# Will this change to a Trainium2 kernel pass its check?

The kernel runs 3 model parts in a row (tinystar, lstm, stablelm) on the 8 cores of one Trainium2 chip. It is written with Tile and Bass and kept as a source tree under src/, which a build step joins into one file. The check builds it, runs it in the instruction-level simulator with the race detector on, and compares the outputs with a reference. The source before the change passes.

## The change

~~~diff
--- a/src/common/norm.py
+++ b/src/common/norm.py
@@ -1,3 +1,4 @@
+from contextlib import nullcontext
 from src.common.types import P, Act, Alu
 def stats(s, chunks, p, eps):
     for i, x in enumerate(chunks):
@@ -10,8 +11,9 @@
     s.dve.wait_self()
     s.dve.mark(nc.vector.tensor_scalar(p.rstd[:], p.mv[:, 1:2], eps, None, Alu.add))
     s.done(s.dve, p.st, p.mv, p.rstd)
-def power(lanes, c, p):
-    lanes.nc.gpsimd.tensor_tensor(p.rstd[:], p.rstd[:], c.minus_half[:], Alu.pow)
+def power(lanes, c, p, send=None):
+    with lanes.tc.issue_after(send.ins) if send is not None else nullcontext():
+        lanes.nc.gpsimd.tensor_tensor(p.rstd[:], p.rstd[:], c.minus_half[:], Alu.pow)
 def centre(s, out, x, p):
     return s.dve.mark(s.lanes.nc.vector.tensor_scalar(out, x, p.mv[:, 0:1], p.rstd[:, 0:1], Alu.subtract, Alu.mult))
 def turn(s, c, bank, ps, tiles, ready):
--- a/src/duet.py
+++ b/src/duet.py
@@ -62,7 +62,7 @@
         for n, (pieces, sends) in enumerate(zip(self.pieces(), self.sends())):
             steps.run(lanes, arena, c, ls, n, self.exchange, self.turn(3), pieces, sends)
             if n == 3:
-                norm.power(lanes, c, sl)
+                norm.power(lanes, c, sl, self.exchange.cc.last_trigger)
         outputs.tokens(self.exchange, ls)
         with Section(lanes, "last_rows") as s:
             self.qkv(2)(s)
~~~

## Review

The diff makes norm.power in src/duet.py issue after self.exchange.cc.last_trigger by way of lanes.tc.issue_after. This look asks where last_trigger, issue_after and norm.power occur in src/, and which lines set the trigger.

~~~text
$ grep -rnE 'last_trigger|issue_after|norm\.power|power\(|\.cc\b' src
src/duet.py:65:                norm.power(lanes, c, sl)
src/tinystar/project.py:54:    norm.power(lanes, c, p)
src/tinystar/ffn.py:54:    norm.power(lanes, c, p)
src/common/norm.py:13:def power(lanes, c, p):
src/common/exchange.py:7:        self.cc = self.open.__enter__()
src/common/exchange.py:11:            assert self.used == len(self.cc.sems), f"{self.used} sends"
src/common/exchange.py:14:        sem = self.cc.sems[self.used]
src/common/exchange.py:16:        inc = self.cc.remote_dma_broadcast_einops(every, mine, remote_sem=sem, repeat=pattern)
src/common/exchange.py:17:        self.cc.wait_inc(sem, inc, acquire=[every])
~~~

The grep found power called at src/duet.py:65, src/tinystar/project.py:54 and src/tinystar/ffn.py:54; last_trigger and issue_after occur nowhere in src/, so they belong to a library. This look, from the hunk in src/duet.py, asks what comes before and after line 65 and which sends the loop makes.

~~~text
$ cat -n src/duet.py | sed -n '20,80p'
20	        return lambda s: s.give(("inputs", n // 2), s.dve, cell.by_step(s, s.dve, self.ls, n // 2, n % 2))
21	    def own_inputs(self, i):
22	        def piece(s):
23	            s.sp.wait(s.dve, s.dve.n)
24	            project.own_columns(s, self.c, self.ls, i, self.own[i])
25	        return piece
26	    def project(self, i):
27	        return lambda s: project.pair(s, self.arena, self.c, self.ls, i, 7)
28	    def first_rows(self, s):
29	        project.first_rows(s, self.arena, self.c, self.ls, 6)
30	    def statistics(self, s):
31	        heads.statistics(s, self.sl)
32	        load.own_input(s, self.c, self.sl, self.own[4])
33	    def turned(self, s):
34	        heads.turned(s, self.arena, self.c, self.sl)
35	    def qkv(self, part):
36	        return lambda s: heads.project(s, self.arena, self.c, self.sl, part)
37	    def spread(self, s):
38	        n = heads.rotate(s, self.sl)
39	        heads.spread(s, self.arena, self.c, self.sl, n)
40	    def pieces(self):
41	        low, high = (0, 1), (2, 3)
42	        return (
43	            (self.pump(2), self.second_drive, self.own_inputs(0), self.by_step(2), self.by_step(3), self.drive(1, low), self.turn(1)),
44	            (self.pump(2), self.own_inputs(1), self.drive(1, high), self.turn(3)),
45	            (self.pump(2), self.project(0), self.first_rows, self.by_step(4), self.turn(3)),
46	            (self.pump(2), self.by_step(5), self.own_inputs(2), self.drive(2, low), self.drive(2, high), self.statistics, self.turn(1)),
47	            (self.pump(2), self.turned, self.by_step(6), self.turn(3)),
48	            (self.pump(2), self.by_step(7), self.own_inputs(3), self.drive(3, low), self.drive(3, high), self.turn(1)),
49	            (self.pump(2), self.qkv(0), self.project(1), self.turn(2)),
50	            (self.pump(2), self.qkv(1), self.project(2), self.turn(2)),
51	        )
52	    def sends(self):
53	        ls, sl, gather = self.ls, self.sl, self.exchange.gather
54	        inputs = lambda n: lambda: start.send_inputs(ls, self.exchange, n)
55	        rows = lambda i: lambda: self.outputs.rows(self.exchange, ls, i)
56	        return ((inputs(4),), (inputs(5),), (lambda: gather(sl.x[:], ls.first[:]), inputs(6)), (inputs(7),), (rows(0),), (), (rows(1),), (rows(2),))
57	    def run(self, x, outputs):
58	        self.outputs = outputs
59	        lanes, arena, c, ls, sl = self.lanes, self.arena, self.c, self.ls, self.sl
60	        start.turned(lanes, arena, c, ls, x, self.exchange)
61	        start.start_state(lanes, arena, c, ls)
62	        for n, (pieces, sends) in enumerate(zip(self.pieces(), self.sends())):
63	            steps.run(lanes, arena, c, ls, n, self.exchange, self.turn(3), pieces, sends)
64	            if n == 3:
65	                norm.power(lanes, c, sl)
66	        outputs.tokens(self.exchange, ls)
67	        with Section(lanes, "last_rows") as s:
68	            self.qkv(2)(s)
69	            self.stream.pump(s, len(self.stream.loads) - self.stream.sent)
70	            self.keys.turn(s, 32 - self.keys.next)
71	            self.spread(s)
72	            self.project(3)(s)
73	        outputs.rows(self.exchange, ls, 3)
74	        outputs.store(0)
75	        with Section(lanes, "decode") as s:
76	            d = attend.Decode(s, arena, c, sl)
77	            d.prepare()
78	            for g in range(4):
79	                d.scores(g)
80	            for g in range(4):
~~~

The first grep showed that last_trigger and issue_after are not defined in src/. This look, from those two names in the diff, asks where lib/concourse defines and uses them.

~~~text
$ grep -rnE 'last_trigger|issue_after' lib/concourse
(library or docs, not printed)
~~~

The src/duet.py lines showed that power follows step 3, whose pieces include statistics and whose sends include inputs(7). The library search pointed to lib/concourse/tile.py, lines 638, 976-1008 and 1707-1825. Open hazards: an ordering cycle or block assertion, a Pool queue block, and a lost wait on sl.rstd. This look asks what issue_after asserts and adds.

~~~text
$ cat -n lib/concourse/tile.py | sed -n '1700,1779p'
(library or docs, not printed)
~~~

Lines 1706-1724 answered: issue_after asserts that the instruction is in the current basic block and, for plain instructions that the block traces on that instruction's engine (a collective's ready signalling aside), adds issue order with no wait for it to finish. The search also pointed to lines 976-1008 and 1105 of lib/concourse/tile.py. This look asks which instruction becomes last_trigger, and on which engine its queue runs.

~~~text
$ cat -n lib/concourse/tile.py | sed -n '966,1045p'
(library or docs, not printed)
~~~

Lines 989-1008 answered: last_trigger is the remote-DMA trigger issued through nc.gpsimd, the engine that also runs power. Whether the trigger of inputs(7) stands in the current block is open. This look, from self.cc in src/common/exchange.py, asks how that file sends and waits, and whether anything guards its receive buffers.

~~~text
$ grep -rnE . src/common/exchange.py
1:from src.common.types import GROUPS
2:class Exchange:
3:    def __init__(self, tc, sems, buffers):
4:        self.tc, self.used = tc, 0
5:        self.open = tc.collective(replica_groups=GROUPS, shared_outs=buffers, sems=sems)
6:    def __enter__(self):
7:        self.cc = self.open.__enter__()
8:        return self
9:    def __exit__(self, *args):
10:        if args[0] is None:
11:            assert self.used == len(self.cc.sems), f"{self.used} sends"
12:        return self.open.__exit__(*args)
13:    def gather(self, every, mine, pattern="R p f -> S p R f"):
14:        sem = self.cc.sems[self.used]
15:        self.used += 1
16:        inc = self.cc.remote_dma_broadcast_einops(every, mine, remote_sem=sem, repeat=pattern)
17:        self.cc.wait_inc(sem, inc, acquire=[every])
~~~

Lines 13-17 answered: each gather takes its own semaphore in turn, sends, then calls wait_inc with the receive buffer in acquire. It did not show where in the step the send is traced. This look, from the steps.run call at src/duet.py:63, asks where the sends, the sections and the step's waits are placed, and in which block.

~~~text
$ cat -n src/lstm/steps.py | sed -n '1,60p'
1	from src.common.order import Section
2	from src.lstm import cell
3	def run(lanes, arena, c, p, n, exchange, wait, pieces, after):
4	    i, t = divmod(n, 2)
5	    with Section(lanes, f"step{n}") as s:
6	        if n == 0:
7	            state = p.h0t
8	            first, ready = cell.back(s, arena, p, 0, 0, state)
9	            wait(s)
10	            ready, _ = (cell.by_step(s, s.dve, p, 0, k) for k in range(2))
11	            s.pe.wait(s.dve, ready)
12	            cell.drive(s, arena, c, p, 0, range(4), (0,))
13	            first = ready = s.pe.n
14	            s.done(s.pe, state)
15	        else:
16	            state = p.state[(n - 1) // 2]
17	            first, ready = cell.back(s, arena, p, i, t, state[:, (n - 1) % 2])
18	            s.hand(s.pe, state)
19	        cell.advance(s, arena, p, i, t, ready)
20	        s.sp.wait(s.pe, first)
21	        for piece in pieces:
22	            piece(s)
23	    exchange.gather(p.state[i][:, t], p.send[t][:])
24	    for piece in after:
25	        piece()
~~~

Lines 3-25 answered: the section closes at line 22, the state gather is at line 23 and the later sends at 24-25, so after step 3 the last trigger should belong to inputs(7). The reader of rstd is open. This look, from heads.statistics and heads.turned in src/duet.py, asks how sl.rstd is released and taken back.

~~~text
$ cat -n src/stablelm/heads.py | sed -n '1,50p'
1	from src.common import norm
2	from src.common.types import P, Act, Alu, Axis
3	from src.stablelm.config import BATCH, E, EPS, GROUPS, HALF, HEADS, KT, OWN, PER, ROT
4	def halves(p):
5	    x = p.x[:].rearrange("b r n -> b (r n)")
6	    return [x[:, h * 512:(h + 1) * 512] for h in range(2)]
7	def statistics(s, p):
8	    norm.stats(s, halves(p), p, EPS)
9	    s.done(s.dve, p.x)
10	def turned(s, arena, c, p):
11	    ready = [norm.centre(s, p.xn[:, h * 512:(h + 1) * 512], x, p) for h, x in enumerate(halves(p))]
12	    s.done(s.dve, p.mv, p.rstd, p.xn, p.x)
13	    for h, lane in enumerate((s.dve, s.act)):
14	        ps = arena.bank16(6 + h)
15	        n = norm.turn(s, c, 6 + h, ps, [p.xn[:, k * P:(k + 1) * P] for k in range(4 * h, 4 * h + 4)], ready[h])
16	        lane.wait(s.pe, n)
17	        for k in (*range(4 * h, 4 * h + 4), *range(8 + 4 * h, 12 + 4 * h)):
18	            i = k % 4
19	            norm.scale(s, lane, p.ht[:, k, :], ps[:, i * P:(i + 1) * P], p.vec[:, k:k + 1], p.vec[:, KT + k:KT + k + 1])
20	        s.give(6 + h, lane)
21	        s.done(lane, p.ht, p.vec, arena.pairs[3])
22	    s.done(s.pe, p.xn, c.ident, arena.pairs[3])
23	def project(s, arena, c, p, n):
24	    nc = s.lanes.nc
25	    bank, cols = 6 + n % 2, slice(n * OWN, (n + 1) * OWN)
26	    s.claim(s.pe, bank)
27	    ps = arena.bank(bank)[:, 0:OWN]
28	    for k in range(KT):
29	        nc.tensor.matmul(ps, lhsT=p.ht[:, k, :], rhs=p.w[n][:, k, :], start=k == 0, stop=False)
30	    k = s.pe.mark(nc.tensor.matmul(ps, lhsT=c.ones[:, 0:P], rhs=p.bias[:, cols], start=False, stop=True))
31	    s.give(p.w[n].name, s.pe, k)
32	    lane, do = (s.dve, nc.vector.tensor_copy) if n % 2 else (s.act, nc.scalar.copy)
33	    lane.wait(s.pe, k)
34	    s.give(bank, lane, lane.mark(do(p.qkv[:, cols], ps)))
35	    s.done(s.pe, p.ht, p.w[n], p.bias, c.ones, arena.pairs[3])
36	    s.done(lane, p.qkv, arena.pairs[3])
37	def rotate(s, p):
38	    nc = s.lanes.nc
39	    x = p.qkv[:, 0:2 * OWN].rearrange("p (h t r) -> p h t r", h=2 * HEADS, r=ROT)[:, :, 0:2, :]
40	    a, b = (p.rot[:, i, :].rearrange("p (h t r) -> p h t r", t=2, r=ROT) for i in range(2))
41	    s.dve.mark(nc.vector.tensor_tensor(a, x, p.cs[:, 0:2, :].unsqueeze(1).to_broadcast([P, 2 * HEADS, 2, ROT]), Alu.mult))
42	    for t in range(2):
43	        one = p.cs[:, 2 + t:3 + t, :].to_broadcast([P, 2 * HEADS, ROT])
44	        s.dve.mark(nc.vector.tensor_tensor(b[:, :, t, :], x[:, :, 1 - t, :], one, Alu.mult))
45	    s.dve.wait_self()
46	    n = s.dve.mark(nc.vector.tensor_tensor(x, a, b, Alu.add))
47	    s.dve.wait_self()
48	    q, k = p.qkv[:, 0:OWN], p.qkv[:, OWN:2 * OWN]
49	    s.dve.mark(nc.vector.tensor_tensor(k, q, k, Alu.mult))
50	    s.dve.wait_self()
~~~

Lines 10-12 answered: in step 4 DVE centres with rstd through norm.centre and releases it at line 12, yet no wait on Pool shows there. Thus the wait must come from the section itself, if anywhere. This look, from the Section import in src/lstm/steps.py, asks how src/common/order.py enters, hands and releases tiles.

~~~text
$ grep -rnE . src/common/order.py
1:class Lane:
2:    def __init__(self, engine, sem):
3:        self.engine, self.sem, self.n, self.seen = engine, sem, 0, {}
4:    def mark(self, inst, by=1):
5:        inst.then_inc(self.sem, by)
6:        self.n += by
7:        return self.n
8:    def wait(self, other, n):
9:        if n > self.seen.get(other, 0):
10:            self.engine.wait_ge(other.sem, n)
11:            self.seen[other] = n
12:    def wait_self(self):
13:        self.wait(self, self.n)
14:class Lanes:
15:    def __init__(self, tc):
16:        nc = tc.nc
17:        self.tc, self.nc = tc, nc
18:        self.pe = Lane(nc.tensor, tc.alloc_semaphore("lane_pe"))
19:        self.act = Lane(nc.scalar, tc.alloc_semaphore("lane_act"))
20:        self.dve = Lane(nc.vector, tc.alloc_semaphore("lane_dve"))
21:        self.pool = Lane(nc.gpsimd, tc.alloc_semaphore("lane_pool"))
22:        self.sp = Lane(nc.sync, None)
23:        self.dmas = []
24:    def dma(self, name):
25:        lane = Lane(None, self.tc.alloc_semaphore(name))
26:        self.dmas.append(lane)
27:        return lane
28:class Section:
29:    def __init__(self, lanes, name):
30:        self.lanes, self.name, self.keys, self.credits, self.arrivals = lanes, name, {}, {}, {}
31:        self.ends, self.hands = {}, []
32:        self.pe, self.act, self.dve, self.pool, self.sp = lanes.pe, lanes.act, lanes.dve, lanes.pool, lanes.sp
33:    def _all(self):
34:        return [self.pe, self.act, self.dve, self.pool, self.sp, *self.lanes.dmas]
35:    def __enter__(self):
36:        for lane in self._all():
37:            lane.n, lane.seen = 0, {}
38:        self.guard = self.lanes.tc.tile_critical(name=self.name, done=self.keys)
39:        self.guard.__enter__()
40:        return self
(67 lines in all)
~~~

Lines 35-40 answered in part: a section is a tile_critical whose lane counts restart, with releases passed as done=self.keys. The remaining lines of src/common/order.py, 41-67, are named by that total. This look asks how hand and done work, what happens at the section's exit, and whether rstd waits on Pool at entry.

~~~text
$ cat -n src/common/order.py | sed -n '41,67p'
41	    def done(self, lane, *tensors):
42	        self.ends.setdefault(lane, {}).update((t.name, t) for t in tensors)
43	    def hand(self, lane, *tensors, skip=0):
44	        self.hands.append((lane, lane.n + skip, tensors))
45	    def give(self, what, lane, n=None):
46	        self.credits.setdefault(what, []).append((lane, lane.n if n is None else n))
47	    def claim(self, lane, *what):
48	        for one in what:
49	            for other, n in self.credits.pop(one, ()):
50	                lane.wait(other, n)
51	    def arrived(self, lane, tensor):
52	        for dma, n in self.arrivals.get(tensor.name, ()):
53	            lane.wait(dma, n)
54	    def load(self, lane, out, in_, *tensors, engine=None, run=None):
55	        cap = {"max_dma_last_dim": run} if run else {}
56	        n = lane.mark((engine or self.lanes.nc.sync).dma_start(out=out, in_=in_, **cap), 16)
57	        if tensors:
58	            self.done(lane, *tensors)
59	        return n
60	    def __exit__(self, *args):
61	        if args[0] is None:
62	            for lane, n, tensors in self.hands:
63	                self.keys.setdefault((lane.sem, min(n, lane.n)), []).extend(t[:] for t in tensors)
64	            for lane in self._all():
65	                if lane.n:
66	                    self.keys.setdefault((lane.sem, lane.n), []).extend(t[:] for t in self.ends.get(lane, {}).values())
67	        return self.guard.__exit__(*args)
~~~

Lines 60-67 answered: exit files each lane's done tensors under its count; no wait on rstd is written there, so whether Tile adds a wait for rstd is still open. This look, from send_inputs, rstd and minus_half in the lines read, asks which send inputs(7) makes, from what source, and where rstd and the constant are placed.

~~~text
$ grep -rnE 'gather\(|def send_inputs|\brstd\b|minus_half|\.state\b|\.send\b|state=|send=|tile_critical|\.xs\b|Exchange\(' src
src/duet.py:56:        return ((inputs(4),), (inputs(5),), (lambda: gather(sl.x[:], ls.first[:]), inputs(6)), (inputs(7),), (rows(0),), (), (rows(1),), (rows(2),))
src/duet.py:95:            self.exchange.gather(sl.mixall[half][:].rearrange("p r u b -> p r (u b)"), sl.mixt[half][:].rearrange("p u b -> p (u b)"))
src/duet.py:98:        self.exchange.gather(sl.y2all[:], sl.y2[:])
src/outputs.py:12:        exchange.gather(self.y0[:, :, :], ls.y0[:])
src/outputs.py:14:        exchange.gather(self.y1[i][:, :, :], ls.y1[i][:].rearrange("b t u -> b (t u)"))
src/tinystar/layers.py:7:        exchange.gather(p.kvall[l][:], p.kv[:])
src/tinystar/project.py:65:        s.done(s.dve, p.ht, p.rstd)
src/tinystar/plan.py:22:        self.rstd = act.take("ts_rstd", [P, 1], F32)
src/schedule.py:41:    buffers = [*(t[:] for t in (*ts.kvall, *ls.xt, *ls.state, sl.x, *sl.mixall, sl.y2all)), *outputs.buffers()]
src/schedule.py:43:    with Exchange(tc, SENDS, buffers) as exchange:
src/common/norm.py:11:    s.dve.mark(nc.vector.tensor_scalar(p.rstd[:], p.mv[:, 1:2], eps, None, Alu.add))
src/common/norm.py:12:    s.done(s.dve, p.st, p.mv, p.rstd)
src/common/norm.py:14:    lanes.nc.gpsimd.tensor_tensor(p.rstd[:], p.rstd[:], c.minus_half[:], Alu.pow)
src/common/norm.py:16:    return s.dve.mark(s.lanes.nc.vector.tensor_scalar(out, x, p.mv[:, 0:1], p.rstd[:, 0:1], Alu.subtract, Alu.mult))
src/common/order.py:38:        self.guard = self.lanes.tc.tile_critical(name=self.name, done=self.keys)
src/common/consts.py:11:        self.minus_half = region.take("minus_half", [P, 1], F32)
src/common/consts.py:26:            n = s.dve.mark(nc.vector.memset(self.minus_half[:], -0.5))
src/common/consts.py:28:            s.act.mark(nc.scalar.activation(self.spark[:], self.minus_half[:], Act.Exp))
src/common/consts.py:29:            s.done(s.act, self.spark, self.minus_half)
src/common/consts.py:33:            s.done(s.dve, self.ident, self.ones, self.minus_half, ident32)
src/common/exchange.py:13:    def gather(self, every, mine, pattern="R p f -> S p R f"):
src/lstm/start.py:29:def send_inputs(p, exchange, n):
src/lstm/start.py:30:    exchange.gather(p.xt[n][:], p.xsend[:, n].rearrange("p f b -> p (f b)"))
src/lstm/project.py:5:    src = p.xs[i][:, :, bass.ds(c.pid % FT, 1), :].rearrange("p t f b -> p t (f b)")
src/lstm/project.py:6:    s.load(lane, p.xown[:, 2 * i:2 * i + 2, :], src, p.xown, p.xs[i])
src/lstm/project.py:12:        last = nc.tensor.matmul(ps, lhsT=p.w_own[:, k, :], rhs=p.state[i][:, :, k, :], start=k == 0, stop=k == KT - 1)
src/lstm/project.py:24:    s.done(s.pe, p.w_own, p.state[i], p.yt, c.ident, arena.pairs[bank // 2])
src/lstm/cell.py:13:    n = lane.mark(do(p.xs[i][:, t].rearrange("p f (b r) -> p f b r", r=8), view))
src/lstm/cell.py:14:    s.done(lane, p.xs[i], src)
src/lstm/cell.py:22:            nc.tensor.matmul(out, lhsT=p.w_in[:, k, q * P:(q + 1) * P], rhs=p.xs[i][:, steps[0]:steps[-1] + 1, k, :], start=i > 0 and q % 2 == 0 and k == 0, stop=False,
src/lstm/cell.py:27:    s.done(s.pe, p.w_in, p.b_in, p.xs[i], c.ones, arena.pairs[i % 2])
src/lstm/cell.py:58:    s.dve.mark(nc.vector.tensor_tensor(p.send[t][:], p.gate[:, OUT, :], p.prod[:, 0, :], Alu.mult))
src/lstm/cell.py:59:    s.hand(s.dve, p.send[t])
src/lstm/plan.py:8:        self.state = [act.take(f"ls_state{i}", [P, 2, KT, SEQS], BF16) for i in range(4)]
src/lstm/plan.py:10:        self.xs = [act.take(f"ls_xs{i}", [P, 2, FT, SEQS], BF16) for i in range(4)]
src/lstm/plan.py:12:        self.send = [act.take(f"ls_send{i}", [P, SEQS], BF16) for i in range(2)]
src/lstm/steps.py:16:            state = p.state[(n - 1) // 2]
src/lstm/steps.py:23:    exchange.gather(p.state[i][:, t], p.send[t][:])
src/stablelm/plan.py:26:        self.rstd = early.take("sl_rstd", [P, 1], F32)
src/stablelm/heads.py:12:    s.done(s.dve, p.mv, p.rstd, p.xn, p.x)
~~~

The grep answered: inputs(7) is the gather at src/lstm/start.py:30 from xsend into xt[7], so its trigger is the last one before power; sl_rstd is taken at src/stablelm/plan.py:26. Sharing of its region stays open. This look, from line 1724 and the edge at 1825, asks what _queue_behind queues, refuses or skips.

~~~text
$ cat -n lib/concourse/tile.py | sed -n '1780,1840p'
(library or docs, not printed)
~~~

Lines 1809-1826 answered: _queue_behind adds a NoSync edge to the instructions traced in the block on the trigger's engine, save those named in _collective_ready_signals; those lines contain no refusal and remove no edge. Still open: tile_critical's entry waits for rstd, its basic-block handling, wait_inc, and the region of sl_rstd. The verdict asks whether the changed kernel passes with this added Pool order.

## Verdict

1. The change adds only an issue order: after step 3, the Pool power on sl.rstd is queued behind last_trigger (norm.py hunk; tile.py:1706-1724, 1809-1826). No tile, size or semaphore changes in the diff.
2. Which trigger: steps.py:23-25 gathers the state, then runs inputs(7), the gather at start.py:30. It is issued on gpsimd and stored at tile.py:989-1008, so the engines match and the edge takes effect.
3. Refusal or deadlock: the trigger is traced before power, so the edge points backward to an earlier instruction. Its source is xsend[:, 7], not rstd. The reader of rstd is centre in step 4 (heads.py:10-12, duet.py:47), traced later. No cycle appears in these lines. The assertion at tile.py:1718 needs the trigger in the current block; sends and power both follow the section's exit, so it likely holds. tile_critical and wait_inc were not read, so this is open but light.
4. Data race on rstd: before, DVE wrote it in statistics (norm.py:11-12), Pool rewrote it, and DVE read it in step 4. No manual wait on Pool is written in heads.py:10-12; the wait likely comes from tile_critical's entry, which was not read. The change removes no edge there: the heaviest risk, open, likely covered.
5. Memory: sl_rstd's region (stablelm/plan.py:26) was not followed; placement is unchanged. Likely outcome: passes.

Forecast: passes.

## The check

~~~text
tile_stack_tinystar_lstm_stablelm.py: 33 modules, 1518 lines
Relative error of output 0 in the simulator: 4.693e-03
Relative error of output 1 in the simulator: 4.977e-03
Relative error of output 2 in the simulator: 6.113e-03
1 passed
~~~

## What the pass rests on

The verdict's question was answered: the check printed 1 passed. Power takes rstd from the step 3 section, which releases it through done at src/common/norm.py:12 and src/common/order.py:38. This look, from tile_critical there, asks where lib/concourse/tile.py and its neighbours define what done means and check its keys.

~~~text
$ grep -rnE 'def tile_critical|done: |done=|_critical_done|done keys' lib/concourse
(library or docs, not printed)
~~~

The grep placed tile_critical at lib/concourse/tile_rust.pyi:849, with done as a map from a semaphore and count to access patterns at line 854. This look asks what a key promises to later accesses of rstd, what holds for a tile left out of it, and what the build refuses.

~~~text
$ cat -n lib/concourse/tile_rust.pyi | sed -n '849,925p'
(library or docs, not printed)
~~~

Lines 849-855 gave only the signature of tile_critical, so what a key promises and what the build refuses stayed unanswered. This look, from the words done= and tile_critical in those lines, asks which page in docs/ describes the rules for done and for tiles left out of it.

~~~text
$ grep -rnE 'done=|`done`|done\[' docs
(library or docs, not printed)
~~~

The docs search pointed to docs/trainium-docs/programming-models/02-tile.md, lines 118-160: a tile under several keys counts as finished when all are reached, and with done= the ordering is divided between Tile and the kernel. This look asks how entry waits are placed and what happens when a key is too early.

~~~text
$ cat -n docs/trainium-docs/programming-models/02-tile.md | sed -n '133,164p'
(library or docs, not printed)
~~~

The docs page answered: with done=, later code depending on what the section does to a listed tile is held until the count listed for it, which stands for the end of the body's work on that tile. No printed line refuses a key set too early. This patch asks whether listing sl.rstd one DVE count early breaks the ordering that the issue order leaves to that key.

The NoSync edge from the inputs(7) trigger gives power a place on Pool but no wait for DVE. What makes the rstd read safe is the count under which the step 3 section lists it, at or after the tensor_scalar at src/common/norm.py:11. The patch lists sl.rstd one DVE count before that write. Pool should then run power without an order against the DVE write, and the race detector should report a data race on sl_rstd.

~~~diff
--- a/src/stablelm/heads.py
+++ b/src/stablelm/heads.py
@@ -6,6 +6,8 @@
     return [x[:, h * 512:(h + 1) * 512] for h in range(2)]
 def statistics(s, p):
     norm.stats(s, halves(p), p, EPS)
+    s.ends[s.dve].pop(p.rstd.name)
+    s.hand(s.dve, p.rstd, skip=-1)
     s.done(s.dve, p.x)
 def turned(s, arena, c, p):
     ready = [norm.centre(s, p.xn[:, h * 512:(h + 1) * 512], x, p) for h, x in enumerate(halves(p))]
~~~

The build should succeed; the run should fail.

~~~text
tile_stack_tinystar_lstm_stablelm.py: 33 modules, 1520 lines
E   concourse.bass_interp.WorkerFailure: Worker process crashed during simulation: 1 (exit code 1), 2 (exit code 1), 3 (exit code 1), 4 (exit code 1), 5 (exit code 1), 6 (exit code 1), 7 (exit code 1), 8 (exit code 1)
E   Worker 1 raised RuntimeError: Attempt to read data for sbuf tensor timed_kernel/sl_rstd_211 (id: 124) accessed memory that's potentially conflicting with
E     - timed_kernel/ts_x1_95 (debug: Some(OpDebugInfo(OpDebugInfoData { op_name: None, tensorizer_id: None, filename: Some("tile_stack_tinystar_lstm_stablelm.py"), lineno: Some(40), bass_funcname: Some("common_arena__Arena.place"), kernel_name: Some("test_tile_stack_tinystar_lstm_stablelm:timed_kernel"), 
E    [len(self.mem_ids) = 157]
E   caused by RuntimeError: in instruction I-2707: OpDebugInfo(OpDebugInfoData { op_name: None, tensorizer_id: None, filename: Some("tile_stack_tinystar_lstm_stablelm.py"), lineno: Some(228), bass_funcname: Some("common_norm__power"), kernel_name: Some("test_tile_stack_tinystar_lstm_stablelm:timed_kernel"), 
E   (The other workers' errors are in this exception's `raised`, and on stderr.)
1 failed
~~~

## Why

The change issues the Pool `power` on `sl_rstd` after the `inputs(7)` trigger; the diff adds no semaphore wait. `src/common/norm.py:12` and `src/common/order.py:64-66` still list `sl_rstd` under step 3's last DVE count, which covers the write at `norm.py:11`. The changed kernel passed. With the change kept and the tile listed one DVE count below its write's, all eight workers failed, worker 1 in the read of `power`. The early count was not run without the issue order, so that order's share in the failure is not isolated.

The try forecast a RaceCondition; the read check spoke instead: the bytes were last written through `ts_x1`, a sharing left unfollowed.

To carry away: with `sl_rstd` listed at the section's last DVE count, the kernel passed with and without the issue order; with that order and a count below its write's, the read in `power` failed.

Read before the verdict: src/duet.py:20-80, lib/concourse/tile.py:1700-1779, lib/concourse/tile.py:966-1045, src/lstm/steps.py:1-60, src/stablelm/heads.py:1-50, src/common/order.py:41-67, lib/concourse/tile.py:1780-1840.
